# Will this change to a Trainium2 kernel pass its check?

The kernel runs 3 model parts in a row (siglip, confl, internlm) on the 8 cores of one Trainium2 chip. It is written with Tile and Bass and kept as a source tree under src/, which a build step joins into one file. The check builds it, runs it in the instruction-level simulator with the race detector on, and compares the outputs with a reference. The source before the change passes.

## The change

~~~diff
--- a/src/common/plan.py
+++ b/src/common/plan.py
@@ -44,12 +44,12 @@
     yield chain(86272, 94464, ("normS", BF, 128, 4, 288), ("normL", BF, 128, 8, 256))
     yield chain(94880, 128480, ("sw_qkv", BF, 128, 3, 9, 144), ("sw_o", BF, 128, 2, 1152), ("sw_up", BF, 128, 9, 538), ("sw_down", BF, 128, 5, 1152))
     yield chain(94464, 102656, ("v0", BF, 128, 32, 128))
-    yield chain(102656, 110848, ("iw_o", BF, 128, 2, 2048))
+    yield chain(102656, 110848, ("v1", BF, 128, 32, 128))
     yield chain(112096, 128480, ("v2", BF, 128, 32, 128), ("v3", BF, 128, 32, 128))
     yield chain(128480, 175584, ("cw_f1up", BF, 128, 8, 512), ("cw_f1down", BF, 128, 4, 1024), ("cw_qkv", BF, 128, 3, 8, 128), ("cw_o", BF, 128, 1, 1024),
                 ("cw_pw1", BF, 128, 2, 8, 128), ("cw_pw2", BF, 128, 1, 1024), ("cw_f2up", BF, 128, 8, 512), ("cw_f2down", BF, 128, 4, 1024))
     yield chain(128480, 144864, ("iw_qkv", BF, 128, 16, 512))
-    yield chain(144864, 153056, ("v1", BF, 128, 32, 128))
+    yield chain(144864, 153056, ("iw_o", BF, 128, 2, 2048))
     yield chain(175584, SLAB, ("kTc", BF, 128, 128, 128))
     yield chain(191968, 208352, ("rowT", BF, 1, 2048), ("sg_qkv", BF, 128, 3, 9, 144))
 def tables():
--- a/src/internlm/plan.py
+++ b/src/internlm/plan.py
@@ -1,8 +1,8 @@
-KEYS = 43
-W = KEYS + 7
-WO = W + 6
-KEY = (*range(KEYS, KEYS + 7), W + 7)
-VALS = (KEYS - 1, W + 9, W + 8, W + 10)
+FIRST = 42
+KEY = (*range(FIRST, FIRST + 5), FIRST + 14, FIRST + 15, FIRST + 16)
+W = FIRST + 8
+VALS = (FIRST + 5, FIRST + 6, FIRST + 7, FIRST + 17)
+WO = FIRST + 18
 KB, VB = 16, 32
 def vectors(vec, row, ins):
     for t in range(2):
--- a/src/prologue.py
+++ b/src/prologue.py
@@ -1,4 +1,5 @@
 from src.common import consts, vectors
+from src.common.exchange import ARRIVE
 from src.confl import plan as cplan
 from src.internlm import plan as iplan
 from src.siglip import entry, qkv
@@ -27,20 +28,27 @@
     nc.tensor.wait_ge(s.col_act, 1)
     vectors.columns(nc, a, vs, a["rowS"], ps, loaded, s.vec_pe, slice(18, None))
 def later(nc, a, s, stream, ins):
-    nc.sync.wait_ge(s.v_pe, 4)
+    wait = lambda sem, n: nc.sync.wait_ge(sem, ARRIVE * n)
+    wait(s.gat[0], 1)
+    iplan.keys(nc, a, stream, ins, range(2))
+    wait(s.sct[0][1], 2)
+    nc.sync.wait_ge(s.vec_pe, 3)
+    iplan.keys(nc, a, stream, ins, range(2, 5))
+    wait(s.sct[1][1], 2)
     iplan.values(nc, a, stream, ins, 0)
-    iplan.keys(nc, a, stream, ins, range(2))
-    nc.sync.wait_ge(s.vec_pe, 3)
-    nc.sync.wait_ge(s.up_pe, 1)
-    iplan.keys(nc, a, stream, ins, range(2, 7))
-    nc.sync.wait_ge(s.gat[1], 48)
+    wait(s.sct[0][1], 3)
+    iplan.values(nc, a, stream, ins, 1)
+    wait(s.sct[1][1], 3)
+    iplan.values(nc, a, stream, ins, 2)
+    wait(s.gat[1], 3)
     iplan.weights(nc, a, stream, ins)
+    iplan.keys(nc, a, stream, ins, range(5, 7))
+    wait(s.sct[1][1], 4)
+    iplan.keys(nc, a, stream, ins, range(7, 8))
+    wait(s.gat[1], 4)
+    iplan.values(nc, a, stream, ins, 3)
+    wait(s.gat[1], 6)
     iplan.last(nc, a, stream, ins)
-    iplan.keys(nc, a, stream, ins, range(7, 8))
-    iplan.values(nc, a, stream, ins, 2)
-    nc.sync.wait_ge(s.dn_pe, 40)
-    nc.sync.wait_ge(s.conv, 16)
-    iplan.values(nc, a, stream, ins, 1)
 def columns(nc, a, s, vt, vc):
     vectors.columns(nc, a, vt, a["rowT"], a.f32(4, vt.w), (s.vec_in3, 16 * len(vt.loads)), s.vec_pe)
     vectors.keep(nc, a.f32(4, vt.w), a["taps"][:, :], (s.vec_pe, 3), s.vec_dve)
--- a/src/schedule.py
+++ b/src/schedule.py
@@ -9,7 +9,6 @@
 from src.confl import plan as cplan
 from src.confl import qkv as cqkv
 from src.internlm import keys, mix, scores, spread
-from src.internlm import plan as iplan
 from src.internlm import qkv as iqkv
 from src.siglip import attn as sattn
 from src.siglip import chain as schain
@@ -116,8 +115,7 @@
         send()
     key(7)
     warm(nc, a, 16, 0)
-def tail(nc, a, s, stream, ins, full):
-    iplan.values(nc, a, stream, ins, 3)
+def tail(nc, a, s, full):
     outputs.send(nc, s, full[2], a["y1_1"][:, :], 0, s.yout1)
     table(nc, a, ACT.Exp, 5)
     iqkv.project(nc, a, s, 6)
@@ -148,7 +146,7 @@
         prologue.first(nc, a, s, stream, ins, vs, vc, vt)
         prologue.later(nc, a, s, stream, ins)
         blocks(nc, a, s, stream, vs, vc, vt, full)
-        tail(nc, a, s, stream, ins, full)
+        tail(nc, a, s, full)
         mix.values(nc, a, s, stream)
         mix.project(nc, a, s, stream)
         mix.collect(nc, a, s)
--- a/src/siglip/plan.py
+++ b/src/siglip/plan.py
@@ -1,5 +1,5 @@
 from src.siglip.config import DH
-X0, X1, X2, X3, WQ, WK, WV, WO, UP, DOWN, DOWN_T, BO, BD, GM, BM = range(15)
+X0, X1, X2, X3, WQ, WK, WV, UP, DOWN, DOWN_T, WO, BO, BD, GM, BM = range(15)
 def vectors(vec, ins):
     g = lambda n: ins[f"siglip_{n}"]
     for n in ("b_a", "g_a"):
@@ -20,11 +20,11 @@
 def load_rest(nc, a, s, stream, ins):
     g = lambda n: ins[f"siglip_{n}"]
     put = lambda i, out, in_: stream.load(nc.sync, i, out, in_)
-    nc.sync.wait_ge(s.zero, 1)
-    put(WO, a["sw_o"][0:DH, :, :], g("w_o").rearrange("(h p) n -> p h n", p=DH))
     put(UP, a["sw_up"][:, :, :], rows(g("w_up"), 9))
     put(DOWN, a["sw_down"][:, 0:4, :], rows(g("w_down")[0:512, :], 4))
     put(DOWN_T, a["sw_down"][0:26, 4, :], g("w_down")[512:538, :])
+    nc.sync.wait_ge(s.zero, 1)
+    put(WO, a["sw_o"][0:DH, :, :], g("w_o").rearrange("(h p) n -> p h n", p=DH))
     for i, n in ((BO, "b_o"), (BD, "b_down"), (GM, "g_m"), (BM, "b_m")):
         put(i, a["brow"][:, i - BO, :], g(n).rearrange("(g w) -> g w", g=4))
 
~~~

## Review

The diff moves v1 and iw_o in the memory plan of src/common/plan.py and renumbers load indices elsewhere. The question for this look: which tiles share the bytes 94464 to 153056 and how does chain order them?

~~~text
$ cat -n src/common/plan.py | sed -n '1,75p'
1	from concourse import mybir
2	BF, F = mybir.dt.bfloat16, mybir.dt.float32
3	SLAB = 208896
4	def chain(o, end, *items):
5	    out = {}
6	    for name, dtype, *shape in items:
7	        n = 4 if dtype == F else 2
8	        for s in shape[1:]:
9	            n *= s
10	        out[name] = (o, shape, dtype)
11	        o += -(-n // 32) * 32
12	    assert o <= end, (items[0][0], o, end)
13	    return out
14	def constants():
15	    yield chain(0, 2176, ("ident", BF, 128, 128), ("sel", BF, 128, 2, 32), ("gsum", F, 128, 128), ("selg", BF, 4, 128),
16	                ("perm", BF, 128, 128), ("fold", F, 128, 32), ("ident32", F, 128, 128), ("junk", F, 128, 8), ("ones", F, 128, 1))
17	    yield chain(2176, 11072, ("biasA", BF, 128, 9), ("gainA", F, 128, 9), ("colC", BF, 128, 96), ("vecS", F, 128, 64),
18	                ("vecC", F, 128, 96), ("taps", F, 128, 17), ("brow", BF, 4, 8, 288), ("qkvb", F, 128, 6), ("biasL", BF, 128, 4, 256))
19	def owner():
20	    both = lambda name, dtype, n: ((name + "0", dtype, 128, n), (name + "1", dtype, 128, n))
21	    yield chain(11072, 22528, ("xown", F, 128, 2, 288), *both("xn", BF, 288), *both("tmp", F, 288), ("normO", BF, 128, 2, 256),
22	                *both("hsend", BF, 288), ("st", F, 128, 2, 6), ("mv", F, 128, 2, 2), ("tot", F, 128, 2, 4), ("nw", F, 128, 2, 2, 4),
23	                *both("y0_", BF, 288), *both("y1_", BF, 256), ("y2", BF, 128, 256))
24	def exchange():
25	    both = lambda name, *shape: ((name + "0", BF, *shape), (name + "1", BF, *shape))
26	    yield chain(22528, 55296, *both("hall", 128, 8, 288), *both("part", 128, 2, 1152), *both("recv", 128, 2, 1152), *both("hid", 128, 5, 256))
27	    yield chain(22528, 50176, ("h1", BF, 128, 9, 512), ("xnat", BF, 128, 4, 1152), ("xn1_0", BF, 128, 1152), ("xn1_1", BF, 128, 1152),
28	                ("st1", F, 128, 4, 3, 6), ("mv1", F, 128, 4, 2), ("nx1", F, 128, 2, 2), ("nw1", F, 128, 2, 2, 2), ("x64", BF, 64, 1152))
29	    yield chain(50176, 55296, ("y2all", BF, 128, 8, 256))
30	def scratch():
31	    yield chain(55296, 67776, ("qT", BF, 128, 2, 512), ("kT", BF, 128, 2, 512), ("V", BF, 128, 4, 144), ("P", BF, 128, 3, 512),
32	                ("PT", BF, 128, 2, 512), ("mixT", BF, 128, 2, 512), ("sm", F, 128, 4, 4))
33	    yield chain(55296, 67776, ("rowS", BF, 1, 5632))
34	    yield chain(67776, 86272, ("cs", BF, 128, 2, 4, 32), ("cexp", BF, 128, 8, 128), ("cosT", BF, 128, 512), ("sinT", BF, 128, 512),
35	                ("swap", BF, 128, 128), ("diag", BF, 128, 15, 128), ("uT", BF, 128, 526), ("qraw", BF, 128, 512), ("kraw", BF, 128, 512),
36	                ("vraw", BF, 128, 2, 256), ("rt", F, 128, 2, 256), ("sig", F, 128, 2, 256), ("cst", F, 128, 4, 6), ("cmv", F, 128, 4, 2),
37	                ("csq", F, 128, 2, 4), ("ctot", F, 128, 2, 4), ("cstall", F, 128, 8, 8), ("cn", BF, 128, 4, 128))
38	    yield chain(68288, 70336, ("inverse", BF, 128, 3, 128))
39	    yield chain(77536, 86272, ("rowL", BF, 4, 10, 256))
40	    yield chain(67776, 86272, ("it1", F, 128, 256), ("it2", F, 128, 128), ("rot", F, 128, 128), ("prod", F, 128, 256), ("vT", BF, 128, 128),
41	                ("vN", BF, 128, 128), ("qI", BF, 128, 128, 2), ("sT", F, 128, 256), ("im", F, 128, 4), ("isum", F, 128, 8),
42	                ("iP", F, 128, 2, 128), ("iPb", BF, 128, 2, 128), ("idiag", BF, 128, 2, 128), ("iPT", BF, 128, 128, 2), ("mixI", BF, 128, 256))
43	def weights():
44	    yield chain(86272, 94464, ("normS", BF, 128, 4, 288), ("normL", BF, 128, 8, 256))
45	    yield chain(94880, 128480, ("sw_qkv", BF, 128, 3, 9, 144), ("sw_o", BF, 128, 2, 1152), ("sw_up", BF, 128, 9, 538), ("sw_down", BF, 128, 5, 1152))
46	    yield chain(94464, 102656, ("v0", BF, 128, 32, 128))
47	    yield chain(102656, 110848, ("iw_o", BF, 128, 2, 2048))
48	    yield chain(112096, 128480, ("v2", BF, 128, 32, 128), ("v3", BF, 128, 32, 128))
49	    yield chain(128480, 175584, ("cw_f1up", BF, 128, 8, 512), ("cw_f1down", BF, 128, 4, 1024), ("cw_qkv", BF, 128, 3, 8, 128), ("cw_o", BF, 128, 1, 1024),
50	                ("cw_pw1", BF, 128, 2, 8, 128), ("cw_pw2", BF, 128, 1, 1024), ("cw_f2up", BF, 128, 8, 512), ("cw_f2down", BF, 128, 4, 1024))
51	    yield chain(128480, 144864, ("iw_qkv", BF, 128, 16, 512))
52	    yield chain(144864, 153056, ("v1", BF, 128, 32, 128))
53	    yield chain(175584, SLAB, ("kTc", BF, 128, 128, 128))
54	    yield chain(191968, 208352, ("rowT", BF, 1, 2048), ("sg_qkv", BF, 128, 3, 9, 144))
55	def tables():
56	    for part in (constants, owner, exchange, scratch, weights):
57	        yield from part()
~~~

By the printed shapes, v1 now lies at 102656 to 110848 over sw_o (102656 to 107264) and sw_up (107264 to 116960); iw_o lies over cw_qkv and cw_o (144864 to 153056). No order appears in chain. The question from the renumbering in the diff: which indices and tiles do keys, values, weights and last use?

~~~text
$ cat -n src/internlm/plan.py | sed -n '1,60p'
1	KEYS = 43
2	W = KEYS + 7
3	WO = W + 6
4	KEY = (*range(KEYS, KEYS + 7), W + 7)
5	VALS = (KEYS - 1, W + 9, W + 8, W + 10)
6	KB, VB = 16, 32
7	def vectors(vec, row, ins):
8	    for t in range(2):
9	        vec.add(f"ilm_g{t}", ins["internlm_g_a"][1024 * t : 1024 * t + 1024], 8)
10	    for n in ("cos", "sin"):
11	        row.add(n, ins[f"internlm_{n}"][0, :], starts=(0, 64))
12	def keys(nc, a, stream, ins, chunks):
13	    src = ins["internlm_k_past"].rearrange("b k s e -> s (b k) e")
14	    for c in chunks:
15	        stream.load(nc.sync, KEY[c], a["kTc"][:, KB * c : KB * c + KB, :], src[:, KB * c : KB * c + KB, :])
16	def values(nc, a, stream, ins, c):
17	    src = ins["internlm_v_past"].rearrange("b k s e -> s (b k) e")
18	    stream.load(nc.sync, VALS[c], a[f"v{c}"][:, :, :], src[:, VB * c : VB * c + VB, :])
19	def weights(nc, a, stream, ins):
20	    lo, i = 0, W
21	    for n in ("w_q", "w_k", "w_v"):
22	        w = ins[f"internlm_{n}"]
23	        for t in range(2):
24	            out = a["iw_qkv"][:, 8 * t : 8 * t + 8, lo : lo + w.shape[1]]
25	            stream.load(nc.sync, i, out, w[1024 * t : 1024 * t + 1024, :].rearrange("(p c) n -> p c n", c=8))
26	            i += 1
27	        lo += w.shape[1]
28	def last(nc, a, stream, ins):
29	    stream.load(nc.sync, WO, a["iw_o"][:, :, :], ins["internlm_w_o"].rearrange("(g p) n -> p g n", p=128))
~~~

The question for this look: where are load indices taken and waited on?

~~~text
$ grep -rnE 'class Stream|def load|def landed|stream\.|iplan|splan|cplan|KEY\b|VALS|\bWO\b|import.* plan' src
src/prologue.py:2:from src.confl import plan as cplan
src/prologue.py:3:from src.internlm import plan as iplan
src/prologue.py:5:from src.siglip import plan as splan
src/prologue.py:7:    splan.vectors(vs, ins)
src/prologue.py:9:    splan.load(nc, a, stream, ins)
src/prologue.py:11:    nc.sync.wait_ge(*stream.at(splan.WV))
src/prologue.py:12:    splan.load_rest(nc, a, s, stream, ins)
src/prologue.py:14:    cplan.load(nc, a, stream, ins, pid)
src/prologue.py:15:    cplan.vectors(vc, vt, ins, pid)
src/prologue.py:16:    iplan.vectors(vc, vt, ins)
src/prologue.py:31:    iplan.values(nc, a, stream, ins, 0)
src/prologue.py:32:    iplan.keys(nc, a, stream, ins, range(2))
src/prologue.py:35:    iplan.keys(nc, a, stream, ins, range(2, 7))
src/prologue.py:37:    iplan.weights(nc, a, stream, ins)
src/prologue.py:38:    iplan.last(nc, a, stream, ins)
src/prologue.py:39:    iplan.keys(nc, a, stream, ins, range(7, 8))
src/prologue.py:40:    iplan.values(nc, a, stream, ins, 2)
src/prologue.py:43:    iplan.values(nc, a, stream, ins, 1)
src/schedule.py:3:from src.common import outputs, own, plan, vectors
src/schedule.py:9:from src.confl import plan as cplan
src/schedule.py:12:from src.internlm import plan as iplan
src/schedule.py:53:    up1 = lambda h, hooks: ff.up(nc, a, s, stream, h, "f1", 10 + 4 * h, 2, C("b_f1up"), cplan.F1UP, hooks)
src/schedule.py:54:    down1 = lambda h, hooks: ff.down(nc, a, s, stream, h, "f1", 10 + 4 * h, (24 + 4 * h, 18 + 4 * h, 6), cplan.F1DOWN, hooks)
src/schedule.py:97:    up2 = lambda j, h, hooks: ff.up(nc, a, s, stream, h, "f2", 18 + 4 * j, 5, C("b_f2up"), cplan.F2UP, hooks)
src/schedule.py:98:    down2 = lambda j, h, hooks, later=None: ff.down(nc, a, s, stream, h, "f2", 18 + 4 * j, (48 + 4 * j, 34 + 4 * j, 14), cplan.F2DOWN, hooks, later)
src/schedule.py:120:    iplan.values(nc, a, stream, ins, 3)
src/internlm/mix.py:3:from src.internlm import plan
src/internlm/mix.py:14:            t.wait_ge(*stream.at(plan.VALS[part]))
src/internlm/mix.py:21:    t.wait_ge(*stream.at(plan.WO))
src/internlm/plan.py:3:WO = W + 6
src/internlm/plan.py:4:KEY = (*range(KEYS, KEYS + 7), W + 7)
src/internlm/plan.py:5:VALS = (KEYS - 1, W + 9, W + 8, W + 10)
src/internlm/plan.py:15:        stream.load(nc.sync, KEY[c], a["kTc"][:, KB * c : KB * c + KB, :], src[:, KB * c : KB * c + KB, :])
src/internlm/plan.py:18:    stream.load(nc.sync, VALS[c], a[f"v{c}"][:, :, :], src[:, VB * c : VB * c + VB, :])
src/internlm/plan.py:25:            stream.load(nc.sync, i, out, w[1024 * t : 1024 * t + 1024, :].rearrange("(p c) n -> p c n", c=8))
src/internlm/plan.py:29:    stream.load(nc.sync, WO, a["iw_o"][:, :, :], ins["internlm_w_o"].rearrange("(g p) n -> p g n", p=128))
src/internlm/qkv.py:4:from src.internlm import plan
src/internlm/qkv.py:12:        v.wait_ge(*stream.at(plan.W + 2 * i + t))
src/internlm/keys.py:1:from src.internlm import plan
src/internlm/keys.py:5:    t.wait_ge(*stream.at(plan.KEY[c]))
(81 lines in all)
~~~

In order, the new loads take indices 42 to 46, then 47 to 49, W at 50 to 55, keys 56 to 58, VALS 59 and WO 60, which follows the diff's call order. All go through stream.load on nc.sync, and readers wait on stream.at. The question: what does stream make of an index, and does a semaphore get reused?

~~~text
$ cat -n src/common/stream.py | sed -n '1,40p'
1	RING = 16
2	class Stream:
3	    def __init__(self, tc):
4	        self.ring = [tc.alloc_semaphore(f"load{i}") for i in range(RING)]
5	    def at(self, i):
6	        return self.ring[i % RING], 16 * (i // RING + 1)
7	    def load(self, eng, i, out, in_):
8	        if i >= RING:
9	            eng.wait_ge(self.ring[i % RING], 16 * (i // RING))
10	        eng.dma_start(out=out, in_=in_).then_inc(self.ring[i % RING], 16)
~~~

The grep showed src/prologue.py calling cplan.load before the changed later(). The question: which indices and tiles do the confl loads take, and do their numbers meet 42?

~~~text
$ cat -n src/confl/plan.py | sed -n '1,60p'
1	from concourse import bass
2	from src.confl.config import TAPS
3	(F1UP, F1DOWN, WQ, WK, WV, WO, COS, SIN, B_F1, B_O, PW1U, PW1G, PW2, B_PW2, F2UP, F2DOWN, B_F2, NORMS) = range(15, 33)
4	ROW = {"b_f1down": (B_F1, 4), "b_o": (B_O, 5), "b_pw2": (B_PW2, 6), "b_f2down": (B_F2, 7)}
5	NORM = ("f1", "a", "c", "f2", "out")
6	def vectors(vec, row, ins, pid):
7	    g = lambda n: ins[f"confl_{n}"]
8	    for n in ("b_f1up", "b_f2up"):
9	        vec.add(n, g(n), 4)
10	    for n in ("b_q", "b_k", "b_v", "g_dw", "b_dw"):
11	        vec.add(n, g(n))
12	    for i, n in enumerate(("b_u", "b_gate")):
13	        vec.add(n, g("b_pw1")[bass.ds(pid * 128 + 1024 * i, 128)])
14	    row.add("taps", g("taps").rearrange("j c -> (j c)"), 1, TAPS)
15	def rows(w, k):
16	    return w.rearrange("(p c) n -> p c n", c=k)
17	def load(nc, a, stream, ins, pid):
18	    g = lambda n: ins[f"confl_{n}"]
19	    put = lambda i, out, in_: stream.load(nc.sync, i, out, in_)
20	    row = lambda n: put(ROW[n][0], a["brow"][:, ROW[n][1], 0:256], g(n).rearrange("(g w) -> g w", g=4))
21	    put(F1UP, a["cw_f1up"][:, :, :], rows(g("w_f1up"), 8))
22	    put(F1DOWN, a["cw_f1down"][:, :, :], rows(g("w_f1down"), 4))
23	    for i, n in enumerate("qkv"):
24	        put(WQ + i, a["cw_qkv"][:, i, :, :], rows(g(f"w_{n}"), 8))
25	    put(WO, a["cw_o"][:, :, :], rows(g("w_o"), 1))
26	    for i, n in enumerate(("cos", "sin")):
27	        put(COS + i, a["cs"][:, i, :, :], g(n).rearrange("(p t) e -> p t e", t=4))
28	    row("b_f1down")
29	    row("b_o")
30	    for i in range(2):
31	        put(PW1U + i, a["cw_pw1"][:, i, :, :], rows(g("w_pw1"), 8)[:, :, bass.ds(pid * 128 + 1024 * i, 128)])
32	    put(PW2, a["cw_pw2"][:, :, :], rows(g("w_pw2"), 1))
33	    row("b_pw2")
34	    put(F2UP, a["cw_f2up"][:, :, :], rows(g("w_f2up"), 8))
35	    put(F2DOWN, a["cw_f2down"][:, :, :], rows(g("w_f2down"), 4))
36	    row("b_f2down")
37	    for i, n in enumerate(NORM):
38	        for j in range(2):
39	            put(NORMS + 2 * i + j, a["rowL"][:, 2 * i + j, :], g(("g_", "b_")[j] + n).rearrange("(g w) -> g w", g=4))
~~~

The grep showed the ff and hook calls of src/schedule.py around lines 53 to 120. The question: in what order do the projects and exchanges run?

~~~text
$ cat -n src/schedule.py | sed -n '22,101p'
22	    C1 = lambda n: C(n)[:, 0:1]
23	    key = lambda c: keys.chunk(nc, a, s, stream, c, (4, 7))
24	    got = lambda h, k, factor: chain.collect(nc, a, s, h, k, factor)
25	    take = lambda h: chain.handover(nc, a, s, h, 1, 288)
26	    go = lambda h, k, n: chain.settle(nc, a, s, h, k, n)
27	    out = lambda h, k: own.launch(nc, a, s, h, k, 256)
28	    def finish():
29	        vectors.keep(nc, a.f32(7, vs.w), a["vecS"][:, 0 : vs.w], (s.vec_pe, 2), s.vec_dve)
30	        for eng in (nc.scalar, nc.vector, nc.tensor):
31	            eng.wait_ge(s.vec_dve, 1)
32	    start.run(nc, a, s, stream, S("b_q"), finish)
33	    sattn.run(nc, a, s, stream)
34	    table(nc, a, ACT.Gelu_apprx_tanh, 0)
35	    schain.collect(nc, a, s, 0)
36	    schain.settle(nc, a, s, 0)
37	    own.launch(nc, a, s, 0, 0, 288)
38	    nc.tensor.wait_ge(s.at_x, 4)
39	    tables.norms(nc, a, s, stream)
40	    nc.vector.wait_ge(s.tab_act, 11)
41	    nc.tensor.wait_ge(s.tab_act, 11)
42	    prologue.columns(nc, a, s, vt, vc)
43	    schain.collect(nc, a, s, 1)
44	    up_bias = a["vecS"][:, vs.col["b_up"] : vs.col["b_up"] + 4], S("b_up_t")
45	    sff.up(nc, a, s, stream, 0, up_bias, {0: lambda: schain.settle(nc, a, s, 1), 1: lambda: own.launch(nc, a, s, 1, 0, 288)})
46	    tables.expand(nc, a, s, stream, a["taps"])
47	    cqkv.clear(nc, a, s)
48	    sff.down(nc, a, s, stream, 0, {})
49	    sff.up(nc, a, s, stream, 1, up_bias, {3: lambda: take(0), 4: lambda: go(0, 1, 0)})
50	    sff.down(nc, a, s, stream, 1, {1: lambda: out(0, 1)})
51	    table(nc, a, ACT.Silu, 1)
52	    tables.turn(nc, a, s)
53	    up1 = lambda h, hooks: ff.up(nc, a, s, stream, h, "f1", 10 + 4 * h, 2, C("b_f1up"), cplan.F1UP, hooks)
54	    down1 = lambda h, hooks: ff.down(nc, a, s, stream, h, "f1", 10 + 4 * h, (24 + 4 * h, 18 + 4 * h, 6), cplan.F1DOWN, hooks)
55	    up1(0, {2: lambda: take(1), 3: lambda: go(1, 1, 0)})
56	    down1(0, {0: lambda: out(1, 1)})
57	    nc.tensor.wait_ge(s.tab_dve, 3)
58	    key(0)
59	    up1(1, {1: lambda: got(0, 2, 0.5), 2: lambda: go(0, 2, 1), 3: lambda: own.launch(nc, a, s, 0, 2, 256, False)})
60	    down1(1, {})
61	    cqkv.project(nc, a, s, stream, 0, 3, (26, 6), C1, {1: lambda: got(1, 2, 0.5), 2: lambda: go(1, 2, 1)})
62	    out(1, 2)
63	    cqkv.rotate(nc, a, s, 0)
64	    cqkv.project(nc, a, s, stream, 1, 3, (26, 6), C1)
65	    table(nc, a, ACT.Exp, 2)
66	    cqkv.rotate(nc, a, s, 1)
67	    for h in range(2):
68	        outputs.send(nc, s, full[0], a[f"y0_{h}"][:, :], h, s.yout0)
69	    attn.run(nc, a, s, stream, 8, 4, (32, 26, 6))
70	    table(nc, a, ACT.Sigmoid, 3)
71	    for h in range(2):
72	        got(h, 3, 1.0)
73	        go(h, 3, 2)
74	        out(h, 3)
75	    key(1)
76	    nc.tensor.wait_ge(s.dn_act, 30)
77	    nc.tensor.wait_ge(s.dn_dve, 10)
78	    conv.glu(nc, a, s, stream, 0, 4, C1)
79	    key(2)
80	    conv.glu(nc, a, s, stream, 1, 4, C1)
81	    table(nc, a, ACT.Silu, 4)
82	    nc.tensor.wait_ge(s.kt_act, 6)
83	    conv.taps(nc, a, s)
84	    iqkv.angles(nc, a)
85	    for c in (3, 4):
86	        keys.chunk(nc, a, s, stream, c, (2, 3))
87	    conv.norm(nc, a, s, C1)
88	    nc.tensor.wait_ge(s.kt_act, 10)
89	    for j, h in enumerate((1, 0)):
90	        conv.project(nc, a, s, stream, h, (40 + 4 * j, 30 + 2 * j, 10 + 2 * j), {})
91	    nc.tensor.wait_ge(s.cv_dve, 4)
92	    for h in (1, 0):
93	        got(h, 4, 1.0)
94	        go(h, 4, 3)
95	        out(h, 4)
96	        key(6 - h)
97	    up2 = lambda j, h, hooks: ff.up(nc, a, s, stream, h, "f2", 18 + 4 * j, 5, C("b_f2up"), cplan.F2UP, hooks)
98	    down2 = lambda j, h, hooks, later=None: ff.down(nc, a, s, stream, h, "f2", 18 + 4 * j, (48 + 4 * j, 34 + 4 * j, 14), cplan.F2DOWN, hooks, later)
99	    for t in range(2):
100	        iqkv.fold(nc, a, s, stream, C(f"ilm_g{t}"), t)
101	    up2(0, 1, {})
~~~

Stream.load waits only for load i-16, and confl indices end at 32 plus 9, 41, so 42 follows and numbering is closed. Open: overwrites before last readers, gat and sct counts, what stands behind sync. Question: who increments gat and sct, and who uses nc.sync?

~~~text
$ grep -rnE '\bsct\b|\bgat\b|ARRIVE|nc\.sync|\bs\.zero\b|sw_(qkv|o|up|down)|sg_qkv|rowT' src
src/prologue.py:11:    nc.sync.wait_ge(*stream.at(splan.WV))
src/prologue.py:13:    pid = nc.sync.partition_id()
src/prologue.py:17:    vectors.load(nc.sync, vt, a["rowT"], s.vec_in3)
src/prologue.py:18:    vectors.load_columns(nc.sync, vc, a["colC"], s.vec_in2)
src/prologue.py:30:    nc.sync.wait_ge(s.v_pe, 4)
src/prologue.py:33:    nc.sync.wait_ge(s.vec_pe, 3)
src/prologue.py:34:    nc.sync.wait_ge(s.up_pe, 1)
src/prologue.py:36:    nc.sync.wait_ge(s.gat[1], 48)
src/prologue.py:41:    nc.sync.wait_ge(s.dn_pe, 40)
src/prologue.py:42:    nc.sync.wait_ge(s.conv, 16)
src/prologue.py:45:    vectors.columns(nc, a, vt, a["rowT"], a.f32(4, vt.w), (s.vec_in3, 16 * len(vt.loads)), s.vec_pe)
src/schedule.py:114:    nc.gpsimd.wait_ge(s.gat[1], 96)
src/schedule.py:127:    nc.sync.wait_ge(s.yout0, 16 * 8)
src/schedule.py:128:    nc.sync.wait_ge(s.il_pe, 8)
src/schedule.py:129:    nc.sync.nop().then_inc(s.fin, 1)
src/schedule.py:162:        outputs.store(nc.sync, rows[i], full[i])
src/schedule.py:163:    nc.sync.dma_start(out=outs[2][:, :], in_=a["y2all"][:, :, :].rearrange("p q w -> p (q w)"))
src/internlm/mix.py:2:from src.common.exchange import ARRIVE
src/internlm/mix.py:34:    sem, rounds = ((s.sct[1][0], 7), (s.sct[1][1], 7), (s.conv, 2), (s.free, 2))[n]
src/internlm/mix.py:35:    return sem, ARRIVE * rounds
src/internlm/spread.py:29:    exchange.gather(nc, s, a["hall1"][:, :, 0:256], a["hsend1"][:, 0:256], s.gat[1])
src/internlm/plan.py:15:        stream.load(nc.sync, KEY[c], a["kTc"][:, KB * c : KB * c + KB, :], src[:, KB * c : KB * c + KB, :])
src/internlm/plan.py:18:    stream.load(nc.sync, VALS[c], a[f"v{c}"][:, :, :], src[:, VB * c : VB * c + VB, :])
src/internlm/plan.py:25:            stream.load(nc.sync, i, out, w[1024 * t : 1024 * t + 1024, :].rearrange("(p c) n -> p c n", c=8))
src/internlm/plan.py:29:    stream.load(nc.sync, WO, a["iw_o"][:, :, :], ins["internlm_w_o"].rearrange("(g p) n -> p g n", p=128))
src/internlm/qkv.py:3:from src.common.exchange import ARRIVE
src/internlm/qkv.py:25:    t.wait_ge(s.gat[1], ARRIVE * arrived)
src/common/mlp.py:3:from src.common.exchange import ARRIVE
src/common/mlp.py:7:    t.wait_ge(s.gat[h], ARRIVE * arrived)
src/common/mlp.py:48:    exchange.scatter(nc, s, a[f"recv{h}"][:, u : u + 1, 0:D], a[f"part{h}"][:, u : u + 1, 0:D], s.sct[h][u])
src/common/plan.py:45:    yield chain(94880, 128480, ("sw_qkv", BF, 128, 3, 9, 144), ("sw_o", BF, 128, 2, 1152), ("sw_up", BF, 128, 9, 538), ("sw_down", BF, 128, 5, 1152))
src/common/plan.py:54:    yield chain(191968, 208352, ("rowT", BF, 1, 2048), ("sg_qkv", BF, 128, 3, 9, 144))
src/common/own.py:3:from src.common.exchange import ARRIVE
src/common/own.py:11:        t.wait_ge(s.sct[h][u], ARRIVE * (k + 1))
src/common/own.py:52:    exchange.gather(nc, s, a[f"hall{h}"][:, :, 0:W], a[f"hsend{h}"][:, 0:W], s.gat[h])
src/common/own.py:54:        nc.gpsimd.wait_ge(s.gat[h], ARRIVE * (k + 1))
src/common/exchange.py:1:ARRIVE = 16
src/common/exchange.py:8:    assert i.ins.remote_sem_inc() == ARRIVE, i.ins.remote_sem_inc()
src/common/sems.py:18:        self.gat, self.sct = (self.gat0, self.gat1), ((self.sct00, self.sct01), (self.sct10, self.sct11))
src/confl/plan.py:19:    put = lambda i, out, in_: stream.load(nc.sync, i, out, in_)
(66 lines in all)
~~~

The diff imports ARRIVE from src/common/exchange.py. Question for this look: what does each gat and sct increment stand for, and how many come per exchange?

~~~text
$ cat -n src/common/exchange.py | sed -n '1,80p'
1	ARRIVE = 16
2	def gather(nc, s, out, src, sem):
3	    return nc.gpsimd.remote_dma_broadcast_einops(out, src, remote_sem=sem, local_sem=s.sent, repeat="R p f -> S p R f")
4	def scatter(nc, s, out, src, sem):
5	    return nc.gpsimd.remote_dma_broadcast_einops(out, src, remote_sem=sem, local_sem=s.sent, rearrange="R (S i) u f -> S (R i) u f")
6	def credit(nc, s, sem, *bufs):
7	    i = nc.gpsimd.remote_sem_update_broadcast(sem, s.sent, release=list(bufs))
8	    assert i.ins.remote_sem_inc() == ARRIVE, i.ins.remote_sem_inc()
~~~

ARRIVE is 16 per round; own.py line 11 waits sct[h][u] at ARRIVE*(k+1). Users of s.zero and sg_qkv were not shown. The diff moves UP, DOWN and DOWN_T ahead of the wait on zero. Question: what does zero cover, and who reads these siglip weights?

~~~text
$ grep -rnE 'zero|memset|"sw_|sg_|splan|plan\.(UP|DOWN|WO|DOWN_T|WQ)|vec_pe|plan\.W' src/siglip
src/siglip/ff.py:7:    cols = a["sw_up"][:, :, 0:512].rearrange("p c (q m) -> p c m q", m=4)
src/siglip/ff.py:8:    w = lambda c, m: cols[:, c, m, :] if m < 4 else a["sw_up"][:, c, 512:538]
src/siglip/ff.py:9:    mlp.up(nc, a, s, h, 5 * h, K, w, FF, ACT.Gelu_apprx_tanh, lambda m: bias[0][:, m : m + 1] if m < 4 else bias[1][:, 0:1], 1, stream.at(plan.UP), hooks)
src/siglip/ff.py:13:    nc.tensor.wait_ge(*stream.at(plan.DOWN_T))
src/siglip/ff.py:14:    mlp.down(nc, a, s, h, (12 + 6 * h, 6 + 6 * h, 6), D, lhs, FF, a["sw_down"], ready, stream.at(plan.DOWN), False, hooks)
src/siglip/attn.py:29:    mlp.down(nc, a, s, h, (6 * h, 3 * h, 3 * h), D, lhs, [128, 128], a["sw_o"], ready, stream.at(plan.WO), True, {})
src/siglip/plan.py:19:        stream.load(nc.sync, WQ + i, a["sw_qkv"][:, i, :, :], rows(g(n), 9))
src/siglip/plan.py:23:    nc.sync.wait_ge(s.zero, 1)
src/siglip/plan.py:24:    put(WO, a["sw_o"][0:DH, :, :], g("w_o").rearrange("(h p) n -> p h n", p=DH))
src/siglip/plan.py:25:    put(UP, a["sw_up"][:, :, :], rows(g("w_up"), 9))
src/siglip/plan.py:26:    put(DOWN, a["sw_down"][:, 0:4, :], rows(g("w_down")[0:512, :], 4))
src/siglip/plan.py:27:    put(DOWN_T, a["sw_down"][0:26, 4, :], g("w_down")[512:538, :])
src/siglip/qkv.py:8:    nc.gpsimd.wait_ge(s.vec_pe, 2)
src/siglip/qkv.py:9:    for n in ("sw_o", "qT", "kT", "mixT"):
src/siglip/qkv.py:10:        x = nc.gpsimd.memset(a[n][64:128, :, :], 0.0)
src/siglip/qkv.py:11:    x.then_inc(s.zero, 1)
src/siglip/qkv.py:13:    t, w, ps, bias = nc.tensor, a["sw_qkv"], a.f32(0, 6), a["biasA"]
src/siglip/qkv.py:16:        t.wait_ge(*stream.at(plan.WQ + i))
src/siglip/qkv.py:24:    nc.vector.wait_ge(*stream.at(plan.WQ + i))
src/siglip/qkv.py:26:    nc.vector.tensor_tensor(a["sg_qkv"][:, i, :, :], a["sw_qkv"][:, i, :, :], gain, ALU.mult).then_inc(s.fold_w, 1)
src/siglip/qkv.py:29:    nc.scalar.wait_ge(*stream.at(plan.WK))
src/siglip/qkv.py:31:        x = nc.scalar.activation(a["sg_qkv"][:, 1, c, :], a["sw_qkv"][:, 1, c, :], ACT.Copy, scale=a["gainA"][:, c : c + 1])
src/siglip/qkv.py:37:    t, h1, w = nc.tensor, a["h1"], a["sg_qkv"]
src/siglip/qkv.py:50:        eng.wait_ge(s.zero, 1)
src/siglip/qkv.py:62:    t, h1, w = nc.tensor, a["h1"], a["sg_qkv"]
~~~

Mlp.py line 48 holds the scatter with sct[h][u]. Question: what is ordered on the engines between the last matmul of a down projection and its scatter?

~~~text
$ cat -n src/common/mlp.py | sed -n '1,60p'
1	from concourse import mybir
2	from src.common import exchange, tokens
3	from src.common.exchange import ARRIVE
4	ACT = mybir.ActivationFunctionType
5	def up(nc, a, s, h, n, K, w, sizes, func, bias, arrived, loaded, hooks):
6	    t, hall, hid = nc.tensor, a[f"hall{h}"], a[f"hid{h}"]
7	    t.wait_ge(s.gat[h], ARRIVE * arrived)
8	    t.wait_ge(*loaded)
9	    for m, rows in enumerate(sizes):
10	        ps = a.f32((n + m) % 2, 256)
11	        if n + m > 1:
12	            t.wait_ge(s.up_act, n + m - 1)
13	        for c in range(K):
14	            i = t.matmul(ps[0:rows, :], w(c, m), tokens.half(hall, c), start=c == 0, stop=c == K - 1)
15	        i.then_inc(s.up_pe, 1)
16	        nc.scalar.wait_ge(s.up_pe, n + m + 1)
17	        nc.scalar.activation(hid[0:rows, m, :], ps[0:rows, :], func, bias=bias(m)[0:rows, 0:1]).then_inc(s.up_act, 1)
18	        hooks.get(m, lambda: None)()
19	def pieces(D):
20	    return [(u, lo, min(512, D - lo)) for u in range(2) for lo in range(0, D, 512)]
21	def down(nc, a, s, h, n, D, lhs, sizes, w, ready, loaded, both, hooks, later=None):
22	    t, part, count = nc.tensor, a[f"part{h}"], len(pieces(D)) // 2
23	    t.wait_ge(*loaded)
24	    t.wait_ge(s.dn_act, n[1])
25	    t.wait_ge(s.dn_dve, n[2])
26	    for q, (u, lo, cols) in enumerate(pieces(D)):
27	        ps, dve = a.f32(2 + q % 2, cols), both and q % 2
28	        if q > 1:
29	            t.wait_ge(*((s.dn_dve, n[2] + q // 2) if dve else (s.dn_act, n[1] + (q // 2 if both else q - 1))))
30	        for m, rows in enumerate(sizes):
31	            if q == 0 or (u == 1 and lo == 0):
32	                t.wait_ge(*ready[m] if q == 0 else ready[-1])
33	            i = t.matmul(ps, lhs(m, u), w[0:rows, m, lo : lo + cols], start=m == 0, stop=m == len(sizes) - 1)
34	        i.then_inc(s.dn_pe, 1)
35	        eng = nc.vector if dve else nc.scalar
36	        eng.wait_ge(s.dn_pe, n[0] + q + 1)
37	        out = part[:, u, lo : lo + cols]
38	        (eng.tensor_copy(out, ps) if dve else eng.copy(out, ps)).then_inc(s.dn_dve if dve else s.dn_act, 1)
39	        hooks.get(q, lambda: None)()
40	        if q % count == count - 1:
41	            u and hooks.get("last", lambda: None)()
42	            copies = n[1] + (q // 2 if both else q) + 1, n[2] + ((q + 1) // 2 if both else 0)
43	            send = lambda u=u, copies=copies: scatter(nc, a, s, h, u, D, copies)
44	            send() if later is None else later.append(send)
45	def scatter(nc, a, s, h, u, D, copies):
46	    nc.gpsimd.wait_ge(s.dn_act, copies[0])
47	    nc.gpsimd.wait_ge(s.dn_dve, copies[1])
48	    exchange.scatter(nc, s, a[f"recv{h}"][:, u : u + 1, 0:D], a[f"part{h}"][:, u : u + 1, 0:D], s.sct[h][u])
~~~

Qkv.py lines 9 to 11 memset sw_o, qT, kT and mixT rows 64 to 128, so UP, DOWN and DOWN_T need no wait on zero. Mlp.py sends after dn_act copies, which follow the matmuls. Question: in the tail, where do key(7), the sixth gather, project 6 and the mix readers stand?

~~~text
$ cat -n src/schedule.py | sed -n '99,170p'
99	    for t in range(2):
100	        iqkv.fold(nc, a, s, stream, C(f"ilm_g{t}"), t)
101	    up2(0, 1, {})
102	    down2(0, 1, {})
103	    up2(1, 0, {3: lambda: got(1, 5, 0.5)})
104	    def last_norm():
105	        own.average(nc, a, s, 1, 5)
106	        chain.final(nc, a, s, 1, 5)
107	        spread.square(nc, a, s)
108	    def last_spread():
109	        spread.average(nc, a, s, 11)
110	        spread.normalize(nc, a, s)
111	    rest = []
112	    down2(1, 0, {0: last_norm, 2: last_spread}, rest)
113	    spread.launch(nc, a, s)
114	    nc.gpsimd.wait_ge(s.gat[1], 96)
115	    for send in rest:
116	        send()
117	    key(7)
118	    warm(nc, a, 16, 0)
119	def tail(nc, a, s, stream, ins, full):
120	    iplan.values(nc, a, stream, ins, 3)
121	    outputs.send(nc, s, full[2], a["y1_1"][:, :], 0, s.yout1)
122	    table(nc, a, ACT.Exp, 5)
123	    iqkv.project(nc, a, s, 6)
124	    iqkv.rotate(nc, a, s)
125	    scores.cached(nc, a, s, lambda: own.total(nc, a, s, 0, 5, 256))
126	    scores.softmax(nc, a, s, lambda: own.update(nc, a, s, 0, 5, 256, 0.5))
127	    nc.sync.wait_ge(s.yout0, 16 * 8)
128	    nc.sync.wait_ge(s.il_pe, 8)
129	    nc.sync.nop().then_inc(s.fin, 1)
130	    nc.scalar.wait_ge(s.yout1, 16 * 4)
131	    nc.scalar.nop().then_inc(s.fin1, 1)
132	    own.average(nc, a, s, 0, 5)
133	    chain.final(nc, a, s, 0, 5)
134	    nc.gpsimd.wait_ge(s.y_dve, 4)
135	    outputs.send(nc, s, full[1], a["y1_0"][:, :], 0, s.yout2)
136	def run(tc, ins, outs):
137	    nc = tc.nc
138	    ins = {n: t[(slice(None),) * len(t.shape)] for n, t in ins.items()}
139	    a = Arena(nc, plan.SLAB)
140	    for table in plan.tables():
141	        a.place(table)
142	    s, stream = Sems(tc), Stream(tc)
143	    vs, vc, vt = vectors.Vectors(), vectors.Columns(), vectors.Vectors()
144	    rows = (outs[0], outs[1][0:256, :], outs[1][256:512, :])
145	    full = [nc.dram_tensor(f"full{i}", list(o.shape), BF) for i, o in enumerate(rows)]
146	    done = {(s.fin, 1): [full[0][:, :]], (s.fin1, 1): [full[2][:, :]], (s.fin3, 1): [full[1][:, :]], (s.fin2, 1): a.listed(None, range(8))}
147	    with tc.tile_critical(name="layers", done=done):
148	        prologue.first(nc, a, s, stream, ins, vs, vc, vt)
149	        prologue.later(nc, a, s, stream, ins)
150	        blocks(nc, a, s, stream, vs, vc, vt, full)
151	        tail(nc, a, s, stream, ins, full)
152	        mix.values(nc, a, s, stream)
153	        mix.project(nc, a, s, stream)
154	        mix.collect(nc, a, s)
155	        outputs.send_blocks(nc, s, a["y2all"][:, :, :], a["y2"][:, :], s.last)
156	        nc.scalar.wait_ge(s.yout2, 16 * 4)
157	        nc.scalar.nop().then_inc(s.fin3, 1)
158	        nc.gpsimd.wait_ge(s.sent, 16 * (1 + 24 + 12 + 16 + 4 + 1))
159	        nc.gpsimd.wait_ge(s.last, 16)
160	        nc.gpsimd.nop().then_inc(s.fin2, 1)
161	    for i in (0, 2, 1):
162	        outputs.store(nc.sync, rows[i], full[i])
163	    nc.sync.dma_start(out=outs[2][:, :], in_=a["y2all"][:, :, :].rearrange("p q w -> p (q w)"))
~~~

One wait of the diff stands on gat[1] 6 while src/internlm/spread.py line 29 sends a further gather on gat[1]. Question: what must a core have finished before that gather?

~~~text
$ cat -n src/internlm/spread.py | sed -n '1,45p'
1	from concourse import mybir
2	from src.common import exchange
3	from src.common.rsqrt import rsqrt
4	from src.internlm.config import EPS
5	ALU = mybir.AluOpType
6	AX = mybir.AxisListType
7	BANK = 6
8	def square(nc, a, s):
9	    v, y, tmp = nc.vector, a["y1_1"][:, :], a["tmp1"][:, 0:256]
10	    v.drain()
11	    v.tensor_tensor(tmp, y, y, ALU.mult)
12	    v.drain()
13	    v.tensor_reduce(a["mv"][:, 1, 0:1], tmp, AX.X, ALU.add).then_inc(s.il_sq, 1)
14	def average(nc, a, s, own_done):
15	    nc.tensor.wait_ge(s.il_sq, 1)
16	    nc.tensor.wait_ge(s.own_dve[1], own_done)
17	    nc.tensor.matmul(a.f32(BANK, 1), a["gsum"][:, :], a["mv"][:, 1, 0:1], start=True, stop=True).then_inc(s.il_pe, 1)
18	def normalize(nc, a, s):
19	    v, tot, xn = nc.vector, a["tot"][:, 1, :], a["xn1"][:, 0:256]
20	    v.wait_ge(s.il_pe, 1)
21	    v.tensor_scalar(tot[:, 1:2], a.f32(BANK, 1), -1.0 / 256, -EPS, ALU.mult, ALU.add)
22	    r = rsqrt(v, tot[:, 1:2], a["nw"][:, 1, :, 0:1])
23	    v.drain()
24	    v.tensor_scalar(xn, a["y1_1"][:, :], r, None, ALU.mult)
25	    v.drain()
26	    v.transpose(a["hsend1"][:, 0:256].rearrange("p (c t) -> p c t", c=8), xn.rearrange("p (q c) -> p c q", c=8)).then_inc(s.il_dve, 1)
27	def launch(nc, a, s):
28	    nc.gpsimd.wait_ge(s.il_dve, 1)
29	    exchange.gather(nc, s, a["hall1"][:, :, 0:256], a["hsend1"][:, 0:256], s.gat[1])
~~~

By the tail lines, key(7), the mix readers and project 6 follow spread.launch, which is the sixth gather on gat[1] after launches k 0 to 4, and its average follows sct[1] round 6. Among the parts not yet printed beyond their grep lines are src/internlm/mix.py, src/internlm/keys.py and src/common/own.py. What does the check of the changed kernel say?

## Verdict

1. The change swaps v1 with iw_o, reorders and renumbers loads, and replaces v_pe, up_pe, dn_pe and conv waits by arrival counts.
2. Numbering: NORMS ends at 41; the new loads follow call order as 42 to 60. Stream.load waits for load i-16, so each ring value has one meaning.
3. Siglip: zero covers sw_o, qT, kT, mixT (qkv.py 9 to 11), so UP, DOWN and DOWN_T may precede its wait.
4. Overwrites: kTc chunks 0 to 3 end at 191968; chunk 4 ends at 196064, over rowT, after vec_pe 3. Chunks 5 and 6 lie over sg_qkv, after gat[1] 3. V0 and v1 lie over sw_qkv, sw_o and sw_up; their waits follow siglip down(1) and confl down1(0), whose matmuls precede the dn_act copies and scatters. V2 and v3 come later still. Iw_qkv keeps gat[1] 3; iw_o over cw_qkv and cw_o has gat[1] 6, after attn.run.
5. Counts: a later round needs collects of the former one (own.py 11, mlp.py 7), so the counts should not mix; the sixth gather is spread.launch.
6. Deadlock, the heaviest risk: key(0) needs gat[0] 1, sent at line 37. Keys 1 to 4 need siglip or rowT work. Keys 5, 6 and iqkv.fold need gat[1] 3, sent at line 62; key 7 needs sct[1][1] 4 from line 69. WO and mix wait after the sixth gather. No cycle appears.
7. Still open: mix.py's body and whether arrivals include the own core, likely yes.

Forecast: passes.

## The check

~~~text
tile_stack_siglip_confl_internlm.py: 41 modules, 1427 lines
Relative error of output 0 in the simulator: 3.649e-03
Relative error of output 1 in the simulator: 4.975e-03
Relative error of output 2 in the simulator: 6.486e-03
1 passed
~~~

## What the pass rests on

The changed kernel passed. By src/prologue.py's diff and the plan, iw_qkv (128480 to 144864) replaces cw_f1up and cw_f1down after sct[1][1] 3 and gat[1] 3. Question: does the library describe which check looks first at such a read, the race detector or the conflict check?

~~~text
$ grep -rnE 'potentially conflicting|RaceCondition|race_detect|uninitialized' lib/concourse
(library or docs, not printed)
~~~

The candidate is the guard of the iw_qkv load, which the diff keeps in later(). Question: which lines in src/confl read cw_f1up and cw_f1down, and on what do they wait?

~~~text
$ grep -rnE 'cw_|mlp\.|stream\.at' src/confl/ff.py
6:    cols = a[f"cw_{f}up"][:, :, :].rearrange("p c (q m) -> p c m q", m=len(FF))
7:    mlp.up(nc, a, s, h, n, K, lambda c, m: cols[:, c, m, :], FF, ACT.Silu, lambda m: bias[:, m : m + 1], arrived, stream.at(load), hooks)
11:    mlp.down(nc, a, s, h, pieces, D, lhs, FF, a[f"cw_{f}down"], ready, stream.at(load), False, hooks, later=later)
~~~

The text now in src/prologue.py holds the changed kernel. Question: do the lines of wait sct[1][1] 3 and wait gat[1] 3 occur once each in later()?

~~~text
$ cat -n src/prologue.py | sed -n '28,56p'
28	    nc.tensor.wait_ge(s.col_act, 1)
29	    vectors.columns(nc, a, vs, a["rowS"], ps, loaded, s.vec_pe, slice(18, None))
30	def later(nc, a, s, stream, ins):
31	    wait = lambda sem, n: nc.sync.wait_ge(sem, ARRIVE * n)
32	    wait(s.gat[0], 1)
33	    iplan.keys(nc, a, stream, ins, range(2))
34	    wait(s.sct[0][1], 2)
35	    nc.sync.wait_ge(s.vec_pe, 3)
36	    iplan.keys(nc, a, stream, ins, range(2, 5))
37	    wait(s.sct[1][1], 2)
38	    iplan.values(nc, a, stream, ins, 0)
39	    wait(s.sct[0][1], 3)
40	    iplan.values(nc, a, stream, ins, 1)
41	    wait(s.sct[1][1], 3)
42	    iplan.values(nc, a, stream, ins, 2)
43	    wait(s.gat[1], 3)
44	    iplan.weights(nc, a, stream, ins)
45	    iplan.keys(nc, a, stream, ins, range(5, 7))
46	    wait(s.sct[1][1], 4)
47	    iplan.keys(nc, a, stream, ins, range(7, 8))
48	    wait(s.gat[1], 4)
49	    iplan.values(nc, a, stream, ins, 3)
50	    wait(s.gat[1], 6)
51	    iplan.last(nc, a, stream, ins)
52	def columns(nc, a, s, vt, vc):
53	    vectors.columns(nc, a, vt, a["rowT"], a.f32(4, vt.w), (s.vec_in3, 16 * len(vt.loads)), s.vec_pe)
54	    vectors.keep(nc, a.f32(4, vt.w), a["taps"][:, :], (s.vec_pe, 3), s.vec_dve)
55	    vectors.keep(nc, a["colC"][:, 0 : vc.w], a["vecC"][:, 0 : vc.w], (s.vec_in2, 16 * len(vc.loads)), s.vec_dve)
56	    for eng in (nc.scalar, nc.vector):
~~~

The mlp calls of src/confl/ff.py read cw_f1up and cw_f1down, and lines 41 and 43 of src/prologue.py each stand once. The library search pointed to timeline_sim.py line 176 and race_detector.pyi line 41, and did not show which check looks first. Question: does taking away both waits expose the reads in up1(1) and down1(1)?

The iw_qkv loads overwrite 128480 to 144864, where cw_f1up and cw_f1down lie. The waits on sct[1][1] 3 and gat[1] 3 hold them until down1(1) has sent its parts. Each covers for the other, so both go. The last arrival wait then is sct[0][1] 3, which follows down1(0), while up1(1) and down1(1) still read both tiles on the tensor engine. V2 stays safe, since siglip down(1) precedes down1(0). The kernel should fail with iw_qkv writes unordered against those matmul reads.

~~~diff
--- a/src/prologue.py
+++ b/src/prologue.py
@@ -38,9 +38,7 @@
     iplan.values(nc, a, stream, ins, 0)
     wait(s.sct[0][1], 3)
     iplan.values(nc, a, stream, ins, 1)
-    wait(s.sct[1][1], 3)
     iplan.values(nc, a, stream, ins, 2)
-    wait(s.gat[1], 3)
     iplan.weights(nc, a, stream, ins)
     iplan.keys(nc, a, stream, ins, range(5, 7))
     wait(s.sct[1][1], 4)
~~~

Data race: the race detector likely raises RaceCondition between a DMA write of iw_qkv and a tensor engine read of cw_f1up or cw_f1down in half 1; a conflicting-read message is less likely.

~~~text
tile_stack_siglip_confl_internlm.py: 41 modules, 1425 lines
E   concourse.bass_interp.WorkerRaceCondition: Worker process crashed during simulation: 1 (exit code 1), 2 (exit code 1), 3 (exit code 1), 4 (exit code 1), 5 (exit code 1), 6 (exit code 1), 7 (exit code 1), 8 (exit code 1)
E   Worker 1 raised bass_rust.RaceCondition: Single-core race (core 0)
E   WRITE(timed_kernel/iw_qkv_208) without proper synchronization with prior op READ(timed_kernel/cw_f1up_200) which is PE instruction #648, but this WRITE is only synchronized with PE instructions through #631. The current op is SDMA packets on HWDGE queue of SP (qSPDynamicHW) engines 0,1,2,3,4,5,6,7,8,9,10,11,12,13,14,15 (#64 on engine 0).
E   Prior Instruction I-1804 :  PE Matmult wait:S[up_act]>=13 out=[dt.float32@bank0_set:[[512, 128], [1, 256]]] in=[dt.bfloat16@timed_kernel/hall1_130_set:[[2304, 128], [16, 2], [288, 8], [1, 16]], dt.bfloat16@timed_kernel/cw_f1up_200_set:[[4096, 128], [4, 128]]] start_tensor_calc=True stop_tensor_calc=False tile_size=(128, 128) tile_position=(0, 0)  layer=timed_kernel
E   Current Instruction I-396 :  SP DMACopy wait:S[load2]>=48 out=[dt.bfloat16@timed_kernel/iw_qkv_208_set:[[8192, 128], [512, 8], [1, 256]]] in=[dt.bfloat16@internlm_w_q_set:[[256, 1024], [1, 1], [1, 256]]] queue=qSPDynamicHW mode=Copy oob_is_err=True cce_op=AluOpType.bypass single_packet=False ant_dge_precooked=False  update:S[load2]+=16 layer=timed_kernel
E   Prior READ AP: PhysicalAccessPattern(ap=[[4096, 128], [4, 128]], offset=0, dtype=dt.bfloat16, dynamic_ap_info=None, memref='timed_kernel/cw_f1up_200', memsetref='timed_kernel/cw_f1up_200_set', shape_register=None, bass_ap=None)
E   Current WRITE AP: PhysicalAccessPattern(ap=[[8192, 128], [512, 8], [1, 256]], offset=0, dtype=dt.bfloat16, dynamic_ap_info=None, memref='timed_kernel/iw_qkv_208', memsetref='timed_kernel/iw_qkv_208_set', shape_register=None, bass_ap=None)
E   Shadow view of prior READ:1047
E   Shadow view of current WRITE:1214
E   Prior Instruction Traceback:
E     File "test_sim_stack_siglip_confl_internlm.py", line 1161, in test_tile_stack_siglip_confl_internlm
E       _rtest()
E     File "test_sim_stack_siglip_confl_internlm.py", line 867, in test_tile_stack_siglip_confl_internlm
E       _ret = tile_stack_siglip_confl_internlm_kernel(tc, ins, outs)
E     File "src/main.py:6, in tile_stack_siglip_confl_internlm_kernel
E       schedule__run(tc, ins, outs)
E     File "src/schedule.py:148, in schedule__run
E       schedule__blocks(nc, a, s, stream, vs, vc, vt, full)
E     File "src/schedule.py:58, in schedule__blocks
E       up1(1, {1: lambda: got(0, 2, 0.5), 2: lambda: go(0, 2, 1), 3: lambda: common_own__launch(nc, a, s, 0, 2, 256, False)})
E     File "src/schedule.py:52, in <lambda>
E       up1 = lambda h, hooks: confl_ff__up(nc, a, s, stream, h, "f1", 10 + 4 * h, 2, C("b_f1up"), confl_plan__F1UP, hooks)
E     File "src/confl/ff.py:7, in confl_ff__up
E       common_mlp__up(nc, a, s, h, n, confl_config__K, lambda c, m: cols[:, c, m, :], confl_config__FF, confl_ff__ACT.Silu, lambda m: bias[:, m : m + 1], arrived, stream.at(load), hooks)
E     File "src/common/mlp.py:14, in common_mlp__up
E       i = t.matmul(ps[0:rows, :], w(c, m), common_tokens__half(hall, c), start=c == 0, stop=c == K - 1)
E   Current Instruction Traceback:
E     File "test_sim_stack_siglip_confl_internlm.py", line 1161, in test_tile_stack_siglip_confl_internlm
E       _rtest()
E     File "test_sim_stack_siglip_confl_internlm.py", line 867, in test_tile_stack_siglip_confl_internlm
E       _ret = tile_stack_siglip_confl_internlm_kernel(tc, ins, outs)
E     File "src/main.py:6, in tile_stack_siglip_confl_internlm_kernel
E       schedule__run(tc, ins, outs)
E     File "src/schedule.py:147, in schedule__run
E       prologue__later(nc, a, s, stream, ins)
E     File "src/prologue.py:42, in prologue__later
E       internlm_plan__weights(nc, a, stream, ins)
E     File "src/internlm/plan.py:25, in internlm_plan__weights
E       stream.load(nc.sync, i, out, w[1024 * t : 1024 * t + 1024, :].rearrange("(p c) n -> p c n", c=8))
E     File "src/common/stream.py:10, in load
E       eng.dma_start(out=out, in_=in_).then_inc(self.ring[i % common_stream__RING], 16)
E   caused by RuntimeError: in instruction I-396: OpDebugInfo(OpDebugInfoData { op_name: None, tensorizer_id: None, filename: Some("tile_stack_siglip_confl_internlm.py"), lineno: Some(60), bass_funcname: Some("common_stream__Stream.load"), kernel_name: Some("test_tile_stack_siglip_confl_internlm:timed_kernel"), 
E   (The other workers' errors are in this exception's `raised`, and on stderr.)
1 failed
~~~

## Why

In the changed src/prologue.py, later() holds the iw_qkv loads on nc.sync behind sct[1][1] at 3 rounds and gat[1] at 3 rounds. By src/common/plan.py, iw_qkv covers the bytes of cw_f1up and cw_f1down. The changed kernel passed. With both waits deleted, worker 1 raised RaceCondition: the iw_qkv write was not ordered after a matmul of up1(1) that reads cw_f1up. Both went together, so the run isolates neither; no other guard and no load number was varied alone.

The iw_qkv loads stood behind gat[1] at 48 in the source before the change and in the version that passed; with that wait and the one on sct[1][1] at 3 rounds gone, the first of them raced with a read of cw_f1up.

Read before the verdict: src/common/plan.py:1-75, src/internlm/plan.py:1-60, src/common/stream.py:1-40, src/confl/plan.py:1-60, src/schedule.py:22-101, src/common/exchange.py:1-80, src/common/mlp.py:1-60, src/schedule.py:99-170, src/internlm/spread.py:1-45.
